# Will this change to a Trainium2 kernel pass its check?

The kernel runs 3 model parts in a row (ast, sdxl, stablelm) on the 8 cores of one Trainium2 chip. It is written with Tile and Bass and kept as a source tree under src/, which a build step joins into one file. The check builds it, runs it in the instruction-level simulator with the race detector on, and compares the outputs with a reference. The source before the change passes.

## The change

~~~diff
--- a/src/schedule.py
+++ b/src/schedule.py
@@ -12,8 +12,7 @@
 from src.sdxl import plan as sdxl_plan
 from src.stablelm import layer as lm
 from src.stablelm import plan as lm_plan
-from src.stablelm.config import OUT
-ROW_ORDER = (0, 2, 1)
+from src.stablelm.output import stores
 def run(tc, ins, outs):
     nc = tc.nc
     k = Core(tc, ins, outs)
@@ -23,6 +22,7 @@
     a = ast_plan.Plan(k)
     s = sdxl_plan.Plan(k, a)
     q = lm_plan.Plan(k, s)
+    rows_out = stores(q, outs[2])
     def late():
         hand_over(k, y0_all, "y0", ranks=(0,))
         hand_over(k, y1_all, "y1", ranks=(0,))
@@ -49,16 +49,15 @@
         lm.norm(k, q)
         sdxl.gather(k, s, y1_all)
         lm.project(k, q)
-    store(tc, outs[1], y1_all)
-    store(tc, outs[0], y0_all)
+    store(tc, outs[1][:, :], y1_all[:TOKENS, :])
+    store(tc, outs[0][:, :], y0_all[:TOKENS, :])
     with section(k, "lm", apart=q.rows):
         lm.attend(k, q)
-        for t in ROW_ORDER:
+        for t, _, _ in rows_out:
             hand_over(k, q.rows[t], f"lm_y{t}", ranks=(0,), eng=nc.gpsimd if t == 1 else nc.scalar)
         k.exchange.drain()
-    for t, queue in zip(ROW_ORDER, (nc.sync, nc.scalar, nc.sync)):
-        first, n = OUT[t]
-        store(tc, outs[2][first : first + n, :], q.rows[t], queue)
+    for t, rows, out in rows_out:
+        store(tc, out, rows, nc.sync if t < 2 else nc.scalar)
     print("loads outside the windows:", k.stream.late)
 def stream_order(k, a, s, q):
     return a.items(k, s.memory_items(k)) + sdxl_plan.weights(k) + lm_plan.weights(k)
@@ -66,5 +65,5 @@
     engines = [mybir.EngineType.SP] + [mybir.EngineType.Activation] * (queue is tc.nc.scalar)
     for arm in tc.SwitchCoreId(engines):
         if rank_of(arm) == 0:
-            (queue or tc.nc.sync).dma_start(out=out[:, :], in_=src[: out.shape[0], :])
+            (queue or tc.nc.sync).dma_start(out=out, in_=src)
 
--- a/src/stablelm/config.py
+++ b/src/stablelm/config.py
@@ -11,7 +11,7 @@
 ROTARY = 8
 EPS = 1e-6
 ROWS = ((0, 128), (128, 64))
-OUT = ((0, 128), (128, 64), (192, 128))
+OUT = ((0, 128, WIDTH), (128, 64, WIDTH), (192, 128, WIDTH // 2), (192, 128, WIDTH // 2))
 Y_WIDTH = 1280
 NEVER = -(2.0**100)
 
--- a/src/stablelm/output.py
+++ b/src/stablelm/output.py
@@ -1,5 +1,5 @@
-from src.common.dims import ALU, DIE
-from src.stablelm.config import OWN_COLS, PAIRS, ROWS
+from src.common.dims import ALU, DIE, P
+from src.stablelm.config import OUT, OWN_COLS, PAIRS, ROWS
 from src.stablelm.weights import chunk
 def share_mix(k, p, b):
     for tally in (k.dve, k.act):
@@ -7,40 +7,48 @@
     k.exchange.send(f"lm_mix{b}", lambda me, to: [(p.mixT[:, b, :], p.mix_all[:, me % DIE, b, :])], distances=range(DIE))
     p.got["lm_mix", b] = k.exchange.got(f"lm_mix{b}")
 def project(k, p):
-    nc, (wide, narrow) = k.nc, k.arena.banks[0:2]
+    nc, banks, half = k.nc, k.arena.banks, OWN_COLS // 2
     tally, mark = p.got["lm_x"]
     for eng in (nc.vector, nc.tensor):
         tally.wait(eng, mark)
     last = (PAIRS - 1, DIE - 1)
-    for t, ((first, n), bank) in enumerate(zip(ROWS, (wide, narrow))):
+    for j, bank in enumerate((banks[0], banks[2])):
+        cols = slice(j * half, (j + 1) * half)
         bank.claim(nc.tensor)
-        if t == 1:
-            nc.tensor.matmul(bank.ap[:n, :OWN_COLS], lhsT=k.ident[:n, :n], rhs=p.xres[:n, t, :], start=True, stop=False)
         for b in range(PAIRS):
             tally, mark = p.got["lm_mix", b]
             tally.wait(nc.tensor, mark)
             for i in range(DIE):
-                lhsT, w, tile = p.mix_all[:, i, b, first : first + n], chunk(k, "o", PAIRS * i + b), t * (i % 2)
-                start = (b, i) in (((0, 0),) if t == 0 else ((0, 1),))
-                stop = (b, i) in ((last,) if t == 0 else (last, (PAIRS - 1, DIE - 2)))
-                ins = nc.tensor.matmul(bank.ap[tile * n : (tile + 1) * n, :OWN_COLS], lhsT=lhsT, rhs=w, start=start, stop=stop)
-        m = k.pe.tick(ins)
-        if t == 0:
-            k.pe.wait(nc.vector, m)
-            other = p.xres[:n, t, :]
-        else:
-            k.pe.wait(nc.scalar, m)
-            k.act.wait(nc.vector, k.act.tick(nc.scalar.copy(p.tail[:n], bank.ap[n : 2 * n, :OWN_COLS])))
-            other = p.tail[:n]
-        m = k.dve.tick(nc.vector.tensor_tensor(p.y[:n, t, :], bank.ap[:n, :OWN_COLS], other, op=ALU.add))
+                lhsT, w = p.mix_all[:, i, b, :P], chunk(k, "o", PAIRS * i + b)[:, cols]
+                ins = nc.tensor.matmul(bank.ap[:, :half], lhsT=lhsT, rhs=w, start=(b, i) == (0, 0), stop=(b, i) == last)
+        k.pe.wait(nc.vector, k.pe.tick(ins))
+        m = k.dve.tick(nc.vector.tensor_tensor(p.y[:, 0, cols], bank.ap[:, :half], p.xres[:, 0, cols], op=ALU.add))
         bank.give(k.dve)
         k.dve.wait(nc.gpsimd, m)
-        send_rows(k, p, t, n)
-def send_rows(k, p, t, n):
-    ex = k.exchange
-    dst = lambda rows, me: p.rows[rows][:, OWN_COLS * (me % DIE) : OWN_COLS * (me % DIE + 1)]
-    for rows, dies in ((t, (0, DIE)), (2, (DIE, 2 * DIE))) if t == 0 else ((t, (0, DIE)),):
-        plan = lambda me, to, rows=rows, dies=dies: [(p.y[:n, t, :], dst(rows, me))] if to == 0 and dies[0] <= me < dies[1] else []
-        ex.send(f"lm_y{rows}", plan, distances=range(*dies))
-        ex.got(f"lm_y{rows}")
+        send_rows(k, p, 2 + j, p.y[:, 0, cols], (DIE, 2 * DIE))
+    send_rows(k, p, 0, p.y[:, 0, :], (0, DIE))
+    (first, n), bank = ROWS[1], banks[1]
+    bank.claim(nc.tensor)
+    nc.tensor.matmul(bank.ap[:n, :OWN_COLS], lhsT=k.ident[:n, :n], rhs=p.xres[:n, 1, :], start=True, stop=False)
+    for b in range(PAIRS):
+        for i in range(DIE):
+            lhsT, w, at = p.mix_all[:, i, b, first : first + n], chunk(k, "o", PAIRS * i + b), i % 2 * n
+            stop = (b, i) in (last, (PAIRS - 1, DIE - 2))
+            ins = nc.tensor.matmul(bank.ap[at : at + n, :OWN_COLS], lhsT=lhsT, rhs=w, start=(b, i) == (0, 1), stop=stop)
+    k.pe.wait(nc.scalar, k.pe.tick(ins))
+    k.act.wait(nc.vector, k.act.tick(nc.scalar.copy(p.tail[:n], bank.ap[n : 2 * n, :OWN_COLS])))
+    m = k.dve.tick(nc.vector.tensor_tensor(p.y[:n, 1, :], bank.ap[:n, :OWN_COLS], p.tail[:n], op=ALU.add))
+    bank.give(k.dve)
+    k.dve.wait(nc.gpsimd, m)
+    send_rows(k, p, 1, p.y[:n, 1, :], (0, DIE))
+def send_rows(k, p, rows, src, dies):
+    cols = src.shape[-1]
+    dst = lambda me: p.rows[rows][:, cols * (me % DIE) : cols * (me % DIE + 1)]
+    k.exchange.send(f"lm_y{rows}", lambda me, to: [(src, dst(me))] if to == 0 and dies[0] <= me < dies[1] else [], distances=range(*dies))
+    k.exchange.got(f"lm_y{rows}")
+def stores(p, out):
+    far = out[OUT[2][0] :, :].rearrange("n (i j c) -> n i j c", i=DIE, j=2)
+    near = [(t, p.rows[t][:, :], out[first : first + n, :]) for t, (first, n, _) in enumerate(OUT[:2])]
+    halves = [(t, p.rows[t][:, :].rearrange("n (i c) -> n i c", i=DIE), far[:, :, t - 2, :]) for t in (2, 3)]
+    return [near[0], halves[0], near[1], halves[1]]
 
--- a/src/stablelm/plan.py
+++ b/src/stablelm/plan.py
@@ -5,7 +5,7 @@
 from src.common.dims import ALU, BF16, DIE, F32, HEAD, P
 from src.common.stream import Entry, rows
 from src.common.tally import Slot, Tally
-from src.stablelm.config import CHUNKS, HEADS, LOCAL, NEVER, OUT, OWN, OWN_COLS, PAIRS, PART, POSITIONS, ROTARY, WIDTH, XN_CHUNKS, Y_WIDTH
+from src.stablelm.config import CHUNKS, HEADS, LOCAL, NEVER, OUT, OWN, OWN_COLS, PAIRS, PART, POSITIONS, ROTARY, XN_CHUNKS, Y_WIDTH
 COLUMN_KEYS = ("g_a", "b_a", "b_q", "b_k", "b_v")
 def weights(k):
     half = CHUNKS // 2
@@ -50,7 +50,7 @@
         self.y = a.shared("lm_y", [P, 2, OWN_COLS], BF16)
         self.tail = a.shared("lm_tail", [HEAD, OWN_COLS], F32)
         self.nmb, self.recs = a.kept("nmb", [P, HEADS, 2], BF16, tag="lm_nmb"), sdxl.maxima[2]
-        self.rows = [k.nc.dram_tensor(f"y2_{t}", [n, WIDTH], BF16) for t, (_, n) in enumerate(OUT)]
+        self.rows = [k.nc.dram_tensor(f"y2_{t}", [n, cols], BF16) for t, (_, n, cols) in enumerate(OUT)]
         scratch = SHARED + SHARED_PLAN["scratch"][0] + 1024
         self.angles = a.put("lm_angles", [P, 2, 3, ROTARY], BF16, scratch)
         self.anglesT = a.put("lm_anglesT", [32, 2, POSITIONS], BF16, scratch + 192)
~~~

## Review

The diff rewrites project and send_rows in src/stablelm/output.py and adds a fourth send named lm_y3, all through k.exchange.send and k.exchange.got. The schedule before the change calls lm.project, lm.attend, hand_over and store: in what order do the sections, the hand_over calls and the drain run, and on which engines?

~~~text
$ cat -n src/schedule.py | sed -n '1,75p'
1	from concourse import mybir
2	from src.ast import layer as ast
3	from src.ast import plan as ast_plan
4	from src.common.chip import rank_of
5	from src.common.consts import identity
6	from src.common.core import Core
7	from src.common.dims import BF16, TOKENS
8	from src.common.norm import NormBuffers
9	from src.common.section import hand_over, section
10	from src.sdxl import layer as sdxl
11	from src.sdxl import memory
12	from src.sdxl import plan as sdxl_plan
13	from src.stablelm import layer as lm
14	from src.stablelm import plan as lm_plan
15	from src.stablelm.config import OUT
16	ROW_ORDER = (0, 2, 1)
17	def run(tc, ins, outs):
18	    nc = tc.nc
19	    k = Core(tc, ins, outs)
20	    k.norm = NormBuffers(k)
21	    y0_all = nc.dram_tensor("y0_all", [TOKENS, 768], BF16)
22	    y1_all = nc.dram_tensor("y1_all", [TOKENS, 1280], BF16)
23	    a = ast_plan.Plan(k)
24	    s = sdxl_plan.Plan(k, a)
25	    q = lm_plan.Plan(k, s)
26	    def late():
27	        hand_over(k, y0_all, "y0", ranks=(0,))
28	        hand_over(k, y1_all, "y1", ranks=(0,))
29	    with section(k, "first", apart=(y0_all, y1_all), late=late):
30	        k.stream.add(stream_order(k, a, s, q))
31	        k.stream.window(9)
32	        a.early.load(nc.scalar)
33	        a.cols.load(nc.scalar)
34	        q.load_table(k)
35	        k.start_warm()
36	        identity(k)
37	        k.norm.start(k)
38	        memory.constants(k, s)
39	        def warm():
40	            k.warm(10, k.arena.banks[5])
41	        def more_loads():
42	            s.cols.load(nc.sync)
43	            q.cols.load(nc.sync)
44	            q.load_angles(k, nc.sync)
45	        stages = [lambda: s.cols.turn(k.arena.banks[6]), *lm_plan.constants(k, q, *k.arena.banks[6:8])]
46	        ast.run(k, a, warm, more_loads, stages, s)
47	        sdxl.attention(k, s, a.y0, a.x_mark, lambda: ast.gather(k, a, y0_all))
48	        sdxl.rest(k, s, a.y0, lambda: lm.clear(k, q), lm.in_mlp(k, q))
49	        lm.norm(k, q)
50	        sdxl.gather(k, s, y1_all)
51	        lm.project(k, q)
52	    store(tc, outs[1], y1_all)
53	    store(tc, outs[0], y0_all)
54	    with section(k, "lm", apart=q.rows):
55	        lm.attend(k, q)
56	        for t in ROW_ORDER:
57	            hand_over(k, q.rows[t], f"lm_y{t}", ranks=(0,), eng=nc.gpsimd if t == 1 else nc.scalar)
58	        k.exchange.drain()
59	    for t, queue in zip(ROW_ORDER, (nc.sync, nc.scalar, nc.sync)):
60	        first, n = OUT[t]
61	        store(tc, outs[2][first : first + n, :], q.rows[t], queue)
62	    print("loads outside the windows:", k.stream.late)
63	def stream_order(k, a, s, q):
64	    return a.items(k, s.memory_items(k)) + sdxl_plan.weights(k) + lm_plan.weights(k)
65	def store(tc, out, src, queue=None):
66	    engines = [mybir.EngineType.SP] + [mybir.EngineType.Activation] * (queue is tc.nc.scalar)
67	    for arm in tc.SwitchCoreId(engines):
68	        if rank_of(arm) == 0:
69	            (queue or tc.nc.sync).dma_start(out=out[:, :], in_=src[: out.shape[0], :])
~~~

The diff calls k.exchange.send and k.exchange.got with one name more, lm_y3, and hand_over with q.rows[t] for each of the four. Where in src/ are hand_over, section and the arena banks defined, and where are they and the exchange used?

~~~text
$ grep -rnE 'def (send|got|drain|hand_over|section|claim|give|wait|tick|share_mix|attend)\b|exchange\.(send|got|drain)|\.banks|hand_over\(' src
src/sdxl/self_attention.py:18:    share(k, p, norm, y0, lambda: k.warm(10, k.arena.banks[1]), buffer=p.hTq)
src/sdxl/self_attention.py:19:    k.warm(1, k.arena.banks[5])
src/sdxl/self_attention.py:31:    k.warm(2, k.arena.banks[5])
src/sdxl/self_attention.py:35:    project(k, p, "sdxl_o", p.mix_in, CHUNKS, PIECES, k.arena.banks[0:4], m, HEADS.late_chunks())
src/sdxl/layer.py:23:    k.exchange.send("y1", lambda me, to: [(p.y1[:, :], y1_all[me * OWN : (me + 1) * OWN, :])] if to == 0 else [])
src/sdxl/layer.py:24:    k.exchange.got("y1")
src/sdxl/mlp.py:31:    share(k, p, norm, p.x, lambda: k.warm(10, k.arena.banks[5]))
src/sdxl/mlp.py:40:    nc, banks = k.nc, k.arena.banks
src/sdxl/mlp.py:71:    k.exchange.send("sums", lambda me, to: moves, distances=(slot,), ends=lambda d: f"sums{d}")
src/sdxl/mlp.py:77:    banks = k.arena.banks[0:4]
src/sdxl/memory.py:18:    nc, banks = k.nc, k.arena.banks
src/sdxl/memory.py:36:    nc, bank = k.nc, k.arena.banks[4]
src/sdxl/memory.py:52:    nc, bank = k.nc, k.arena.banks[5]
src/sdxl/memory.py:63:def send(k, p):
src/sdxl/memory.py:67:    k.exchange.send("memory", lambda me, to: key_moves(p, me) + value_moves(p, me))
src/sdxl/memory.py:68:    p.got["memory"] = k.exchange.got("memory")
src/sdxl/cross_attention.py:10:    ready = layer_norm(k, p.x, EPS, NORM_BANKS, g, b, filler=lambda: k.warm(10, k.arena.banks[5]))
src/sdxl/cross_attention.py:13:    k.warm(1, k.arena.banks[5])
src/sdxl/cross_attention.py:14:    for half, bank in enumerate(k.arena.banks[0:2]):
src/sdxl/cross_attention.py:37:    bank = k.arena.banks[(0, 6)[n % 2]]
src/sdxl/cross_attention.py:52:    nc, bank = k.nc, k.arena.banks[7]
src/sdxl/cross_attention.py:70:        bank = k.arena.banks[2 + half]
src/sdxl/cross_attention.py:86:        bank = k.arena.banks[4 + half]
src/sdxl/cross_attention.py:102:    nc, bank = k.nc, k.arena.banks[6]
src/sdxl/cross_attention.py:123:    warm = lambda n: k.warm(n, k.arena.banks[1])
src/sdxl/cross_attention.py:145:    project(k, p, "sdxl_co", p.mix_in, CHUNKS, PIECES, k.arena.banks[0:4], xb_mark)
src/schedule.py:27:        hand_over(k, y0_all, "y0", ranks=(0,))
src/schedule.py:28:        hand_over(k, y1_all, "y1", ranks=(0,))
src/schedule.py:40:            k.warm(10, k.arena.banks[5])
src/schedule.py:45:        stages = [lambda: s.cols.turn(k.arena.banks[6]), *lm_plan.constants(k, q, *k.arena.banks[6:8])]
src/schedule.py:57:            hand_over(k, q.rows[t], f"lm_y{t}", ranks=(0,), eng=nc.gpsimd if t == 1 else nc.scalar)
src/schedule.py:58:        k.exchange.drain()
src/common/norm.py:50:    banks = [k.arena.banks[i] for i in (6, 7, 4, 3)]
src/common/section.py:6:def section(k, name, apart=(), also=(), late=lambda: None):
src/common/section.py:19:def hand_over(k, tensor, name, ranks=range(CORES), eng=None):
src/common/arena.py:97:        self.banks = [Slot(self.psum[:, i, :]) for i in range(8)]
src/common/mlp.py:5:        self.eps, self.gain, self.shift, self.banks = eps, gain, shift, banks
src/common/mlp.py:21:    p.h_ready = layer_norm(k, x, c.eps, c.banks, c.gain, c.shift, out=out, filler=filler, **c.layer_norm)
src/common/mlp.py:37:    nc, banks = k.nc, k.arena.banks
src/common/tally.py:6:    def tick(self, ins, by=1):
(84 lines in all)
~~~

The schedule shows lm.project at line 51 of src/schedule.py as the last call in the body of the section first, and lm.attend, hand_over and drain in the section lm, with hand_over at lines 19 on of src/common/section.py. What does hand_over wait on, and how does section handle the apart tensors?

~~~text
$ cat -n src/common/section.py | sed -n '1,45p'
1	from contextlib import contextmanager
2	from src.common.dims import CORES
3	from src.common.chip import ARMS, rank_of
4	from src.common.tally import Tally
5	@contextmanager
6	def section(k, name, apart=(), also=(), late=lambda: None):
7	    fin = Tally(k.tc, f"done_{name}")
8	    done = {(fin.sem, 1): [t[:] for t in [*k.arena.placed, *also] if t not in apart] + [k.arena.psum[:]]}
9	    k.section_done = done
10	    with k.tc.tile_critical(name=name, done=done):
11	        pool = k.nc.gpsimd
12	        for t in [*k.arena.placed, *also, *(t for t in apart if t not in k.arena.placed)]:
13	            pool.clobber_nop([pool.lower_ap(t[:])])
14	        yield
15	        for tally in (k.pe, k.act, k.dve, k.pool):
16	            tally.wait(pool, tally.at)
17	        pool.sem_inc(fin.sem, 1)
18	        late()
19	def hand_over(k, tensor, name, ranks=range(CORES), eng=None):
20	    eng, arrived = eng or k.nc.gpsimd, k.exchange.arrived(name)
21	    fin = Tally(k.tc, f"handed_{name}")
22	    for arm in eng.switch_core_id(n=ARMS):
23	        if rank_of(arm) in ranks:
24	            eng.wait_ge(arrived.sem, arrived.at)
25	    eng.sem_inc(fin.sem, 1)
26	    k.section_done[fin.sem, 1] = [tensor[:]]
~~~

The schedule calls k.exchange.drain at line 58 of src/schedule.py, and the diff sends through k.exchange.send; the grep pattern showed no line of the class itself in its first 40 lines. Does src/common/exchange.py give each send its own semaphore?

~~~text
$ cat -n src/common/exchange.py | sed -n '1,75p'
1	from concourse import bass
2	from src.common.chip import ARMS, ENGINES, FAR, NEAR, place_of, rank_of
3	from src.common.dims import CORES, DIE
4	from src.common.tally import Tally
5	PORTS = 32
6	class Exchange:
7	    def __init__(self, k):
8	        self.k, self.nc = k, k.nc
9	        self.arrivals, self.departures = {}, {}
10	        self.due = {}
11	    def arrived(self, name):
12	        if name not in self.arrivals:
13	            self.arrivals[name] = Tally(self.k.tc, f"arrived_{name}")
14	        return self.arrivals[name]
15	    def sent(self, name):
16	        if name not in self.departures:
17	            self.departures[name] = Tally(self.k.tc, f"sent_{name}")
18	        return self.departures[name]
19	    def send(self, name, plan, distances=range(CORES), ends=None):
20	        ends = ends or (lambda d: name)
21	        near, far = [d for d in distances if d < DIE], [d for d in distances if d >= DIE]
22	        if far:
23	            groups = ((NEAR, near), (FAR, far))
24	        elif len(near) > 1 and near[0] < 2:
25	            groups = ((NEAR, near[0::2]), (FAR, near[1::2]))
26	        else:
27	            groups = ((NEAR | FAR, near),)
28	        width = ENGINES * (3 - len(groups))
29	        for d in distances:
30	            self.arrived(ends(d))
31	            self.due[ends(d)] = self.due.get(ends(d), 0) + width
32	        counts, idle = set(), []
33	        for arm in self.nc.gpsimd.switch_core_id(n=ARMS):
34	            me = rank_of(arm)
35	            transfers = []
36	            for mask, group in groups:
37	                pieces = []
38	                for d in group:
39	                    moves = plan(me, me ^ d)
40	                    end = dict(write_sem=self.arrived(ends(d)).sem, **place_of(arm, me ^ d))
41	                    moves = [m for src, dst in moves for m in cut(src, dst)]
42	                    if mask == FAR:
43	                        moves = moves[len(moves) // 2 :] + moves[: len(moves) // 2]
44	                    pieces += [([src], [bass.Dst(dst, **end)]) for src, dst in moves]
45	                if pieces:
46	                    transfers.append(bass.RemoteDMATransfer(dma_engine_mask=mask, pieces=pieces))
47	            if transfers:
48	                self.nc.gpsimd.remote_dma_fused(transfers, local_sem=self.sent(name).sem)
49	                counts.add(width * len(transfers))
50	            else:
51	                idle.append(rank_of(arm))
52	        assert len(counts) == 1, (name, counts)
53	        if idle:
54	            for arm in self.nc.gpsimd.switch_core_id(n=ARMS):
55	                if rank_of(arm) in idle:
56	                    self.nc.gpsimd.sem_inc(self.sent(name).sem, max(counts))
57	        self.sent(name).expect(counts.pop())
58	    def got(self, name):
59	        return self.arrived(name), self.arrived(name).expect(self.due.pop(name))
60	    def drain(self, *names):
61	        for name, tally in self.departures.items():
62	            if not names or name in names:
63	                tally.wait(self.nc.gpsimd, tally.at)
64	def cut(src, dst):
65	    side = dst if "SB" in str(dst.space) else src
66	    first, n = side.start_partition(), side.shape[0]
67	    edges = [0] + [e for e in range(1, n) if (first + e) % PORTS == 0] + [n]
68	    return [(src[a:z], dst[a:z]) for a, z in zip(edges, edges[1:])]
~~~

The grep placed tick at line 6 of src/common/tally.py, and the diff relies on claim and give of banks and on dve.wait and pe.wait. What do wait, tick, claim and give do, and does a wait that was already met get skipped?

~~~text
$ cat -n src/common/tally.py | sed -n '1,60p'
1	class Tally:
2	    def __init__(self, tc, name):
3	        self.sem = tc.alloc_semaphore(name)
4	        self.at = 0
5	        self.seen = {}
6	    def tick(self, ins, by=1):
7	        ins.then_inc(self.sem, by)
8	        self.at += by
9	        return self.at
10	    def expect(self, by):
11	        self.at += by
12	        return self.at
13	    def wait(self, eng, mark):
14	        if mark > self.seen.get(eng.engine, 0):
15	            eng.wait_ge(self.sem, mark)
16	            self.seen[eng.engine] = mark
17	class Slot:
18	    def __init__(self, ap):
19	        self.ap = ap
20	        self.credits = []
21	    def claim(self, eng):
22	        for tally, mark in self.credits:
23	            tally.wait(eng, mark)
24	        self.credits = []
25	    def give(self, tally, mark=None):
26	        self.credits.append((tally, tally.at if mark is None else mark))
~~~

The schedule runs lm.project before lm.attend at lines 51 and 55 of src/schedule.py, and the diff replaces the project of src/stablelm/output.py. Which banks, engines and marks did the old version use, and which guards did its sends carry?

~~~text
$ cat -n src/stablelm/output.py | sed -n '1,46p'
1	from src.common.dims import ALU, DIE
2	from src.stablelm.config import OWN_COLS, PAIRS, ROWS
3	from src.stablelm.weights import chunk
4	def share_mix(k, p, b):
5	    for tally in (k.dve, k.act):
6	        tally.wait(k.nc.gpsimd, tally.at)
7	    k.exchange.send(f"lm_mix{b}", lambda me, to: [(p.mixT[:, b, :], p.mix_all[:, me % DIE, b, :])], distances=range(DIE))
8	    p.got["lm_mix", b] = k.exchange.got(f"lm_mix{b}")
9	def project(k, p):
10	    nc, (wide, narrow) = k.nc, k.arena.banks[0:2]
11	    tally, mark = p.got["lm_x"]
12	    for eng in (nc.vector, nc.tensor):
13	        tally.wait(eng, mark)
14	    last = (PAIRS - 1, DIE - 1)
15	    for t, ((first, n), bank) in enumerate(zip(ROWS, (wide, narrow))):
16	        bank.claim(nc.tensor)
17	        if t == 1:
18	            nc.tensor.matmul(bank.ap[:n, :OWN_COLS], lhsT=k.ident[:n, :n], rhs=p.xres[:n, t, :], start=True, stop=False)
19	        for b in range(PAIRS):
20	            tally, mark = p.got["lm_mix", b]
21	            tally.wait(nc.tensor, mark)
22	            for i in range(DIE):
23	                lhsT, w, tile = p.mix_all[:, i, b, first : first + n], chunk(k, "o", PAIRS * i + b), t * (i % 2)
24	                start = (b, i) in (((0, 0),) if t == 0 else ((0, 1),))
25	                stop = (b, i) in ((last,) if t == 0 else (last, (PAIRS - 1, DIE - 2)))
26	                ins = nc.tensor.matmul(bank.ap[tile * n : (tile + 1) * n, :OWN_COLS], lhsT=lhsT, rhs=w, start=start, stop=stop)
27	        m = k.pe.tick(ins)
28	        if t == 0:
29	            k.pe.wait(nc.vector, m)
30	            other = p.xres[:n, t, :]
31	        else:
32	            k.pe.wait(nc.scalar, m)
33	            k.act.wait(nc.vector, k.act.tick(nc.scalar.copy(p.tail[:n], bank.ap[n : 2 * n, :OWN_COLS])))
34	            other = p.tail[:n]
35	        m = k.dve.tick(nc.vector.tensor_tensor(p.y[:n, t, :], bank.ap[:n, :OWN_COLS], other, op=ALU.add))
36	        bank.give(k.dve)
37	        k.dve.wait(nc.gpsimd, m)
38	        send_rows(k, p, t, n)
39	def send_rows(k, p, t, n):
40	    ex = k.exchange
41	    dst = lambda rows, me: p.rows[rows][:, OWN_COLS * (me % DIE) : OWN_COLS * (me % DIE + 1)]
42	    for rows, dies in ((t, (0, DIE)), (2, (DIE, 2 * DIE))) if t == 0 else ((t, (0, DIE)),):
43	        plan = lambda me, to, rows=rows, dies=dies: [(p.y[:n, t, :], dst(rows, me))] if to == 0 and dies[0] <= me < dies[1] else []
44	        ex.send(f"lm_y{rows}", plan, distances=range(*dies))
45	        ex.got(f"lm_y{rows}")
~~~

Those lines showed a tally of its own per send name in src/common/exchange.py lines 11 to 18, that claim waits only on credits left by give, and that old project used banks 0 and 1 while the new one also claims bank 2. Attention was named by lm.attend at line 55 of src/schedule.py: which banks does src/stablelm/attention.py use, and does it give them?

~~~text
$ cat -n src/stablelm/attention.py | sed -n '1,80p'
1	from src.common.dims import ACTF, ALU, AXIS, BF16, HEAD, SCALE
2	from src.stablelm.config import HEADS, LOCAL, PAIRS, PART
3	from src.stablelm.heads import rotate
4	from src.stablelm.output import share_mix
5	CHUNKS = ((0, 0), (LOCAL, PART), (288, 0), (480, 0))
6	def score(k, p, h, t):
7	    nc, bank = k.nc, k.arena.banks[(0, 1, 5)[(2 * h + t) % 3]]
8	    k.dve.wait(nc.tensor, p.sums[PAIRS + h // 2])
9	    bank.claim(nc.tensor)
10	    q, near = p.Q[:, h, t * PART : (t + 1) * PART], (t + 1) * PART
11	    nc.tensor.matmul(bank.ap[:PART, :near], lhsT=q, rhs=p.K[:, h, :near], start=True, stop=False)
12	    nc.tensor.matmul(bank.ap[:PART, near - PART : near], lhsT=k.ident[:, :PART], rhs=p.masks[:, 0, :PART], start=False, stop=True)
13	    tally, mark = p.got["lm_K"]
14	    tally.wait(nc.tensor, mark)
15	    ins = nc.tensor.matmul(bank.ap[:PART, near : near + LOCAL], lhsT=q, rhs=p.K_far[:, h, :], start=True, stop=True)
16	    k.pe.wait(nc.vector, k.pe.tick(ins))
17	    k.dve.tick(nc.vector.tensor_reduce(p.nmb[:PART, h, t : t + 1], bank.ap[:PART, : near + LOCAL], axis=AXIS.X, op=ALU.max, negate=True))
18	    bank.give(k.dve)
19	    p.maxima[h] = k.dve.at
20	def row(k, p, h):
21	    nc = k.nc
22	    bank = k.arena.banks[7]
23	    k.dve.wait(nc.tensor, p.maxima[h])
24	    bank.claim(nc.tensor)
25	    out = bank.ap[HEAD : HEAD + 1]
26	    for t in range(2):
27	        ins = nc.tensor.matmul(out[:, t * PART : (t + 1) * PART], lhsT=p.nmb[:PART, h, t : t + 1], rhs=k.ident[:PART, :PART], start=True, stop=True)
28	    k.pe.wait(nc.scalar, k.pe.tick(ins))
29	    p.rows_done[h] = k.act.tick(nc.scalar.copy(p.Q[HEAD : HEAD + 1, h, :], out[:, :LOCAL]))
30	    bank.give(k.act)
31	def probs(k, p, h):
32	    nc, pt = k.nc, p.PT[h % 2]
33	    k.act.wait(nc.tensor, p.rows_done[h])
34	    q, ident, mask = p.Q[:, h, :], k.ident[:, :PART], p.masks[:, 1, :PART]
35	    near, far = k.arena.banks[2 + h % 2], k.arena.banks[4]
36	    near.claim(nc.tensor)
37	    nc.tensor.matmul(near.ap[:PART, :LOCAL], lhsT=p.K[:, h, :PART], rhs=q, start=True, stop=False)
38	    nc.tensor.matmul(near.ap[:PART, :PART], lhsT=ident, rhs=mask, start=False, stop=True)
39	    last = near.ap[:PART, LOCAL : LOCAL + PART]
40	    nc.tensor.matmul(last, lhsT=p.K[:, h, PART:], rhs=q[:, PART:], start=True, stop=False)
41	    ins = nc.tensor.matmul(last, lhsT=ident, rhs=mask, start=False, stop=True)
42	    k.pe.wait(nc.scalar, k.pe.tick(ins))
43	    pt.claim(nc.scalar)
44	    n = LOCAL + PART
45	    k.act.tick(nc.scalar.activation(pt.ap[:PART, :n], near.ap[:PART, :n], ACTF.Exp, scale=SCALE))
46	    near.give(k.act)
47	    far.claim(nc.tensor)
48	    for c in range(2):
49	        ins = nc.tensor.matmul(far.ap[:PART, c * LOCAL : (c + 1) * LOCAL], lhsT=p.K_far[:, h, c * PART : (c + 1) * PART], rhs=q, start=True, stop=True)
50	    k.pe.wait(nc.scalar, k.pe.tick(ins))
51	    p.probs_done[h] = k.act.tick(nc.scalar.activation(pt.ap[:PART, n : n + 2 * LOCAL], far.ap[:PART, : 2 * LOCAL], ACTF.Exp, scale=SCALE))
52	    far.give(k.act)
53	def values(k, p, h):
54	    nc, width = k.nc, HEAD + 1
55	    k.act.wait(nc.tensor, p.probs_done[h])
56	    bank, pt = k.arena.banks[6], p.PT[h % 2]
57	    bank.claim(nc.tensor)
58	    if h == 0:
59	        tally, mark = p.got["lm_V"]
60	        tally.wait(nc.tensor, mark)
61	    for t in range(2):
62	        out = bank.ap[:PART, (2 * (h % 2) + t) * width : (2 * (h % 2) + t + 1) * width]
63	        chunks = [n for n in range(4) if n != 1 or t == 1]
64	        for n in chunks:
65	            col = CHUNKS[n][0] + t * PART - CHUNKS[n][1]
66	            v = (p.V, p.V_far)[n // 2][:, n % 2, h, :width]
67	            ins = nc.tensor.matmul(out, lhsT=pt.ap[:, col : col + PART], rhs=v, start=n == 0, stop=n == chunks[-1])
68	    m = k.pe.tick(ins)
69	    pt.give(k.pe)
70	    if h % 2 == 0:
71	        return
72	    k.pe.wait(nc.vector, m)
73	    b = h // 2
74	    src = bank.ap[:PART, : 4 * width].rearrange("t (h q e) -> t h q e", h=2, q=2)
75	    rec = p.recs[:PART, b % 2, :].rearrange("t (h q) -> t h q", h=2)
76	    k.dve.wait(nc.vector, k.dve.tick(nc.vector.reciprocal(rec, src[:, :, :, HEAD])))
77	    for side in range(2):
78	        wide = rec[:, side, :].unsqueeze(2).to_broadcast([PART, 2, HEAD])
79	        k.dve.tick(nc.vector.tensor_tensor(p.mix[:PART, :, 2 * b + side, :], src[:, side, :, :HEAD], wide, op=ALU.mult))
80	    bank.give(k.dve)
~~~

Open hazards are bank 2 taken without a credit, a width mismatch between OWN_COLS halves and the row tensors, a short output, and a semaphore pool that ends. Which lines of src/ bind OWN_COLS, WIDTH, TOKENS, xres and lm_y?

~~~text
$ grep -rnE 'OWN_COLS|\bWIDTH =|^TOKENS|TOKENS =|^DIE|^P\b|def chunk|xres|lm_y|import .*(attend|project)|p\.tail|p\.y\b|lm_x"' src
src/main.py:3:DIE = ("core_b", "hbm")
src/sdxl/self_attention.py:4:from src.common.residual import project
src/sdxl/config.py:2:WIDTH = 1280
src/sdxl/layer.py:1:from src.common.attend import attend
src/sdxl/cross_attention.py:3:from src.common.residual import project
src/schedule.py:57:            hand_over(k, q.rows[t], f"lm_y{t}", ranks=(0,), eng=nc.gpsimd if t == 1 else nc.scalar)
src/common/arena.py:63:    lm_xres=(3840, 2048),
src/common/arena.py:77:    lm_y=(46976, 2048),
src/common/dims.py:2:P = 128
src/common/dims.py:4:DIE = 4
src/common/dims.py:5:TOKENS = 768
src/ast/config.py:3:WIDTH = 768
src/ast/layer.py:4:from src.common.attend import attend
src/ast/attention.py:5:from src.common.residual import project
src/stablelm/config.py:1:WIDTH = 2048
src/stablelm/config.py:8:OWN_COLS = 512
src/stablelm/output.py:2:from src.stablelm.config import OWN_COLS, PAIRS, ROWS
src/stablelm/output.py:11:    tally, mark = p.got["lm_x"]
src/stablelm/output.py:18:            nc.tensor.matmul(bank.ap[:n, :OWN_COLS], lhsT=k.ident[:n, :n], rhs=p.xres[:n, t, :], start=True, stop=False)
src/stablelm/output.py:26:                ins = nc.tensor.matmul(bank.ap[tile * n : (tile + 1) * n, :OWN_COLS], lhsT=lhsT, rhs=w, start=start, stop=stop)
src/stablelm/output.py:30:            other = p.xres[:n, t, :]
src/stablelm/output.py:33:            k.act.wait(nc.vector, k.act.tick(nc.scalar.copy(p.tail[:n], bank.ap[n : 2 * n, :OWN_COLS])))
src/stablelm/output.py:34:            other = p.tail[:n]
src/stablelm/output.py:35:        m = k.dve.tick(nc.vector.tensor_tensor(p.y[:n, t, :], bank.ap[:n, :OWN_COLS], other, op=ALU.add))
src/stablelm/output.py:41:    dst = lambda rows, me: p.rows[rows][:, OWN_COLS * (me % DIE) : OWN_COLS * (me % DIE + 1)]
src/stablelm/output.py:43:        plan = lambda me, to, rows=rows, dies=dies: [(p.y[:n, t, :], dst(rows, me))] if to == 0 and dies[0] <= me < dies[1] else []
src/stablelm/output.py:44:        ex.send(f"lm_y{rows}", plan, distances=range(*dies))
src/stablelm/output.py:45:        ex.got(f"lm_y{rows}")
src/stablelm/inputs.py:5:from src.stablelm.config import EPS, OWN, OWN_COLS, Y_WIDTH
src/stablelm/inputs.py:34:        while done < OWN_COLS:
src/stablelm/inputs.py:35:            col = (OWN_COLS * (to % DIE) + done) % Y_WIDTH
src/stablelm/inputs.py:36:            n = min(OWN_COLS - done, Y_WIDTH - col)
src/stablelm/inputs.py:38:                out.append((p.x_odd[row : row + c, col : col + n], p.xres[q : q + c, chunk, done : done + n]))
src/stablelm/inputs.py:41:    ex.send("lm_x", plan, distances=range(DIE))
src/stablelm/inputs.py:42:    p.got["lm_x"] = ex.got("lm_x")
src/stablelm/plan.py:8:from src.stablelm.config import CHUNKS, HEADS, LOCAL, NEVER, OUT, OWN, OWN_COLS, PAIRS, PART, POSITIONS, ROTARY, WIDTH, XN_CHUNKS, Y_WIDTH
src/stablelm/plan.py:34:        self.wv = a.shared("lm_wv", [P, XN_CHUNKS, OWN_COLS], BF16)
src/stablelm/plan.py:35:        self.wk, self.wk_last = a.kept("wide", [P, XN_CHUNKS - 1, OWN_COLS], BF16, tag="lm_wk"), a.kept("onehot", [P, OWN_COLS], BF16, tag="lm_wk9")
src/stablelm/plan.py:37:        self.xres = a.shared("lm_xres", [P, 2, OWN_COLS], BF16)
src/stablelm/plan.py:50:        self.y = a.shared("lm_y", [P, 2, OWN_COLS], BF16)
(42 lines in all)
~~~

Attention lines 35 and 46 showed bank 2 given to k.act after the exponent read, so the claim has a credit; OWN_COLS is 512 and WIDTH 2048. Old project read only the last mix_all columns after its first add; new j=1 rereads all leading ones. Where are mix_all and tail placed, and who calls project?

~~~text
$ grep -rnE 'lm_mix|mix_all|lm_tail|\bproject\(|output\.|import output|attend\(|outs\b|def chunk|"o"|lm_o|alloc_semaphore|POSITIONS =|PAIRS =|OUT =' src
src/main.py:34:def tile_stack_ast_sdxl_stablelm_kernel(tc, ins, outs):
src/main.py:35:    run(tc, ins, outs)
src/sdxl/self_attention.py:35:    project(k, p, "sdxl_o", p.mix_in, CHUNKS, PIECES, k.arena.banks[0:4], m, HEADS.late_chunks())
src/sdxl/layer.py:14:    attend(k, p, HEADS, window=39, before=lambda: memory.spread_values(k, p), gelu=False)
src/sdxl/plan.py:17:    for key in ("o", "cq", "co"):
src/sdxl/cross_attention.py:145:    project(k, p, "sdxl_co", p.mix_in, CHUNKS, PIECES, k.arena.banks[0:4], xb_mark)
src/schedule.py:17:def run(tc, ins, outs):
src/schedule.py:19:    k = Core(tc, ins, outs)
src/schedule.py:51:        lm.project(k, q)
src/schedule.py:52:    store(tc, outs[1], y1_all)
src/schedule.py:53:    store(tc, outs[0], y0_all)
src/schedule.py:55:        lm.attend(k, q)
src/schedule.py:61:        store(tc, outs[2][first : first + n, :], q.rows[t], queue)
src/common/arena.py:76:    lm_mixT=(45440, 1536),
src/common/arena.py:78:    lm_mix_all=(49920, 6144),
src/common/arena.py:79:    lm_tail=(57600, 2048),
src/common/arena.py:83:    lm_mix=(62208, 2048),
src/common/core.py:7:    def __init__(self, tc, ins, outs):
src/common/core.py:8:        self.tc, self.nc, self.ins, self.outs = tc, tc.nc, ins, outs
src/common/tally.py:3:        self.sem = tc.alloc_semaphore(name)
src/common/attend.py:4:def attend(k, p, heads, window, before=None, gelu=True, v_bias=None):
src/common/residual.py:4:def project(k, p, layer, lhs, chunks, pieces, banks, xb_mark, late=()):
src/ast/layer.py:33:        attend(k, p, HEADS, window=(22, 27)[i], v_bias=v_bias)
src/ast/plan.py:26:        out += [Entry(f"ast{i}_{key}", CHUNKS, rows(of(key), 0, CHUNKS)) for key in ("v", "o", "up", "down")]
src/ast/attention.py:22:    project(k, p, f"ast{i}_o", p.mix_in, CHUNKS, PIECES, k.arena.banks[0:2], m)
src/stablelm/config.py:4:POSITIONS = 320
src/stablelm/config.py:10:PAIRS = HEADS // 2
src/stablelm/config.py:14:OUT = ((0, 128), (128, 64), (192, 128))
src/stablelm/output.py:7:    k.exchange.send(f"lm_mix{b}", lambda me, to: [(p.mixT[:, b, :], p.mix_all[:, me % DIE, b, :])], distances=range(DIE))
src/stablelm/output.py:8:    p.got["lm_mix", b] = k.exchange.got(f"lm_mix{b}")
src/stablelm/output.py:9:def project(k, p):
src/stablelm/output.py:20:            tally, mark = p.got["lm_mix", b]
src/stablelm/output.py:23:                lhsT, w, tile = p.mix_all[:, i, b, first : first + n], chunk(k, "o", PAIRS * i + b), t * (i % 2)
src/stablelm/layer.py:3:from src.stablelm import output
src/stablelm/layer.py:53:def project(k, p):
src/stablelm/layer.py:59:def attend(k, p):
src/stablelm/layer.py:61:    output.project(k, p)
src/stablelm/plan.py:38:        self.mix_all = a.shared("lm_mix_all", [P, DIE, PAIRS, LOCAL], BF16)
src/stablelm/plan.py:46:        self.mix = a.shared("lm_mix", [P, 2, HEADS, HEAD], BF16)
src/stablelm/plan.py:48:        self.mixT = a.shared("lm_mixT", [P, PAIRS, LOCAL], BF16)
(45 lines in all)
~~~

The grep placed lm_y at byte 46976 with 2048 bytes and lm_xres at 3840 in src/common/arena.py lines 63 and 77. The tile p.y is now written by halves while a second product still reads mix_all and the weights. Which tiles share bytes with lm_y, and where does mix_all lie?

~~~text
$ cat -n src/common/arena.py | sed -n '38,100p'
38	    PT1=(20096, 4608),
39	    mixT=(24704, 2304),
40	    mixn0=(27008, 384),
41	    mixn1=(27392, 384),
42	    ast_hT=(49920, 4608),
43	    sdxl_hTq=(54528, 7680),
44	    scratch=(30336, 2304),
45	    KTc=(33280, 2560),
46	    Vs=(27776, 2560),
47	    Vc=(35840, 3840),
48	    mem=(57600, 4096),
49	    memT=(62208, 4096),
50	    q2=(7680, 3840),
51	    PTc=(39680, 3840),
52	    mix_tok=(27904, 2560),
53	    hT_all=(49920, 7680),
54	    sdxl_part=(21760, 7680),
55	    ast_hid=(39680, 4608),
56	    ast_part=(44288, 4608),
57	    ast_sums=(62208, 4608),
58	    sums_in=(39680, 10240),
59	    hid=(57600, 7680),
60	    act0=(65280, 768),
61	    act1=(66048, 768),
62	    lm_hT=(0, 3840),
63	    lm_xres=(3840, 2048),
64	    lm_K=(5888, 3072),
65	    lm_V=(8960, 2112),
66	    lm_K_far=(11520, 3072),
67	    lm_V_far=(14592, 2112),
68	    lm_Q=(16704, 3072),
69	    lm_wv=(29440, 10240),
70	    lm_t0=(39680, 768),
71	    lm_t1=(40448, 768),
72	    lm_spun0=(41216, 768),
73	    lm_spun1=(41984, 768),
74	    lm_PT0=(42752, 1344),
75	    lm_PT1=(44096, 1344),
76	    lm_mixT=(45440, 1536),
77	    lm_y=(46976, 2048),
78	    lm_mix_all=(49920, 6144),
79	    lm_tail=(57600, 2048),
80	    lm_raw_k=(57600, 1536),
81	    lm_raw_q=(59136, 1536),
82	    lm_vT=(60672, 1536),
83	    lm_mix=(62208, 2048),
84	    lm_x_odd=(64256, 2560),
85	)
86	SHARED_BYTES = 66816
87	TOTAL = SHARED + SHARED_BYTES
88	class Arena:
89	    def __init__(self, nc):
90	        self.nc = nc
91	        base = nc.alloc_sbuf_tensor("arena", [P, TOTAL // 4], F32)
92	        self.start = nc.sbuf_base - TOTAL if nc.sbuf_base >= TOTAL else 0
93	        self.base = base
94	        self.placed = []
95	        self.ring = self.put("ring", [P, RING // 2], BF16, 0)
96	        self.psum = nc.alloc_psum_tensor("psum", [P, 8, BANK], F32)
97	        self.banks = [Slot(self.psum[:, i, :]) for i in range(8)]
98	    def put(self, name, shape, dtype, offset):
99	        t = self.nc.alloc_sbuf_tensor_at(name, list(shape), dtype, offset=self.start + offset)
100	        self.placed.append(t)
~~~

Line 13 and line 17 of src/common/exchange.py and line 21 of src/common/section.py each allocate a semaphore per name, so lm_y3 costs three more. What does lib/concourse say of the size of the semaphore pool, and how does it compare overlapping DRAM accesses?

~~~text
$ grep -rnE 'def (alloc_semaphore|remote_dma_fused|overlaps?|_overlap\w*|may_overlap|clobber_nop|tile_critical)|[Oo]ut of semaphores|NUM_SEM\w* *=|num_semaphores|free_semaphores|max_outstanding' lib/concourse
(library or docs, not printed)
~~~

In the arena lines lm_y ends at 46976 + 2048 = 49024, below lm_mix_all at 49920 and lm_tail at 57600; ast_part (44288, 4608) and sums_in (39680, 10240) share bytes with it. The lib lines gave no pool size or overlap rule; both stay open. Do the lines of src/ show how chunk returns o weights, and whether the first two layers use all 768 rows that the diff stores?

~~~text
$ grep -rnE 'TOKENS|me \* OWN|rank \* OWN|def chunk|return .*(ring|stream|chunk)|^OWN|valid|pad' src
src/sdxl/config.py:4:OWN_BLOCKS = 10
src/sdxl/config.py:7:OWN_KV = 160
src/sdxl/layer.py:23:    k.exchange.send("y1", lambda me, to: [(p.y1[:, :], y1_all[me * OWN : (me + 1) * OWN, :])] if to == 0 else [])
src/schedule.py:7:from src.common.dims import BF16, TOKENS
src/schedule.py:21:    y0_all = nc.dram_tensor("y0_all", [TOKENS, 768], BF16)
src/schedule.py:22:    y1_all = nc.dram_tensor("y1_all", [TOKENS, 1280], BF16)
src/common/dims.py:5:TOKENS = 768
src/common/dims.py:6:OWN = TOKENS // CORES
src/common/stream.py:93:    return w[first * P : (first + chunks) * P, col : col + cols].rearrange("(c p) m -> p c m", p=P)
src/common/residual.py:14:        return tokens_major(k, out, lhs, w, these, col, cols, start=0 in numbers, stop=chunks - 1 in numbers)
src/ast/config.py:5:OWN_BLOCKS = 6
src/ast/layer.py:44:    k.exchange.send("y0", lambda me, to: [(p.y0[:, :], y0_all[me * OWN : (me + 1) * OWN, :])] if to == 0 else [])
src/ast/plan.py:11:OWN_HEADS = HEADS.units * HEAD
src/stablelm/config.py:5:OWN = 48
src/stablelm/config.py:8:OWN_COLS = 512
src/stablelm/weights.py:5:def chunk(k, name, c, eng=None):
src/stablelm/weights.py:6:    return k.stream.use(f"lm_{name}{c // HALF}", eng)[:, c % HALF, :]
src/stablelm/weights.py:12:    return chunk(k, name, c)
~~~

Lines 5 and 6 of src/stablelm/weights.py show chunk slicing a stream tile into two dimensions, so a column slice of it is legal; stream.use itself was not read. The lines show y0_all and y1_all with TOKENS = 768 rows, but not the length of outs[0] and outs[1]. Does the changed kernel pass the check?

## Verdict

1. Change: the first 128 rows are projected in two 256-column halves in banks 0 and 2; the far die sends each half under lm_y2 or lm_y3, then the near die sends lm_y0 and lm_y1. 2. Bank 2: attention.py:46 gives it to k.act after the read at line 45. Closed. 3. p.y: gpsimd waits for each half's add before its send, and for the second half before lm_y0 reads both. The second add writes other columns than lm_y2 reads. lm_y ends at 46976 + 2048 = 49024, below mix_all at 49920 (arena.py:77-78), which j=1 rereads. Closed. 4. Counts: exchange.py:11-18 and section.py:21 give lm_y3 its own tallies; got collects each due, and drain waits for each departure. Closed. 5. Order: gpsimd issues all four sends before hand_over and drain; the scalar engine's tail copy precedes its hand_over waits, since lm.attend comes first. No cycle seen. 6. Columns: the far view places half j of rank i at 512*i + 256*j, matching cols and the row tensors of 1024 columns. Closed. 7. Open: the semaphore pool, stream.use with a third pass, overlap treatment of the interleaved stores, and output lengths against TOKENS. The interleaved stores weigh most; their elements are disjoint, and they likely come out clean.

Forecast: passes.

## The check

~~~text
tile_stack_ast_sdxl_stablelm.py: 38 modules, 2466 lines
Relative error of output 0 in the simulator: 3.972e-03
Relative error of output 1 in the simulator: 4.804e-03
Relative error of output 2 in the simulator: 5.097e-03
1 passed
~~~

## What the pass rests on

The run passed with error 5.097e-03 on output 2, so the four open points did not fire. The likely load-bearing wait is k.dve.wait on gpsimd before send_rows, per the diff. What do the library lines say of how a read of bytes written through another tensor is reported?

~~~text
$ grep -rnE 'potentially conflicting with|[Uu]ninitialized|class RaceCondition|RaceCondition\(|clobber_nop' lib/concourse
(library or docs, not printed)
~~~

The share_mix lines of the old src/stablelm/output.py put waits on k.dve and k.act before the sends of lm_mix. Which other lines of src/ make gpsimd wait on a tally, so that removing the wait in project would leave the reads of p.y with no other cover?

~~~text
$ grep -rnE 'wait\((k\.)?(nc\.)?(k\.nc\.)?(gpsimd|pool)' src
src/sdxl/layer.py:22:    k.dve.wait(k.nc.gpsimd, p.x_mark)
src/sdxl/mlp.py:29:    tally.wait(k.nc.gpsimd, mark)
src/sdxl/mlp.py:64:                    tally.wait(nc.gpsimd, tally.at)
src/sdxl/memory.py:6:        k.pool.wait(nc.gpsimd, k.pool.at)
src/sdxl/memory.py:13:    k.pe.wait(nc.gpsimd, k.pe.at)
src/sdxl/memory.py:15:        k.pool.wait(nc.gpsimd, k.pool.at)
src/sdxl/memory.py:65:    tally.wait(k.nc.gpsimd, mark)
src/sdxl/memory.py:66:    k.act.wait(k.nc.gpsimd, p.v_own_mark)
src/common/norm.py:28:    k.dve.wait(nc.gpsimd, k.dve.tick(V.tensor_scalar(rs, var, eps, None, ALU.add)))
src/common/norm.py:29:    k.pool.wait(nc.gpsimd, k.pool.at)
src/common/section.py:16:            tally.wait(pool, tally.at)
src/common/mlp.py:23:        tally.wait(nc.gpsimd, tally.at)
src/common/consts.py:5:    k.pool.wait(nc.gpsimd, m)
src/common/consts.py:66:    k.pe.wait(nc.gpsimd, k.pe.at)
src/common/consts.py:67:    k.pool.wait(nc.gpsimd, k.pool.at)
src/common/attend.py:11:            tally.wait(nc.gpsimd, tally.at)
src/common/qkv.py:30:                tally.wait(pool, mark)
src/common/qkv.py:46:        tally.wait(k.nc.gpsimd, tally.at)
src/ast/layer.py:43:    k.dve.wait(k.nc.gpsimd, p.x_mark)
src/ast/mlp.py:50:            tally.wait(nc.gpsimd, tally.at)
src/stablelm/output.py:6:        tally.wait(k.nc.gpsimd, tally.at)
src/stablelm/output.py:27:        k.dve.wait(nc.gpsimd, m)
src/stablelm/output.py:42:    k.dve.wait(nc.gpsimd, m)
src/stablelm/layer.py:12:    k.pe.wait(nc.gpsimd, k.pe.at)
src/stablelm/layer.py:20:    k.pool.wait(nc.gpsimd, k.pool.at)
src/stablelm/inputs.py:12:        tally.wait(nc.gpsimd, tally.at)
src/stablelm/inputs.py:31:    k.act.wait(nc.gpsimd, k.act.at)
src/stablelm/plan.py:110:        k.pool.wait(k.nc.gpsimd, k.pool.at)
src/stablelm/heads.py:61:    k.act.wait(nc.gpsimd, ready)
src/stablelm/heads.py:66:        k.dve.wait(nc.gpsimd, p.sums[-2])
src/stablelm/heads.py:93:        tally.wait(pool, tally.at)
~~~

The changed output.py now holds the passing version. Which lines stand between the add of each half and its send, and what else on gpsimd lies between them?

~~~text
$ cat -n src/stablelm/output.py | sed -n '1,56p'
1	from src.common.dims import ALU, DIE, P
2	from src.stablelm.config import OUT, OWN_COLS, PAIRS, ROWS
3	from src.stablelm.weights import chunk
4	def share_mix(k, p, b):
5	    for tally in (k.dve, k.act):
6	        tally.wait(k.nc.gpsimd, tally.at)
7	    k.exchange.send(f"lm_mix{b}", lambda me, to: [(p.mixT[:, b, :], p.mix_all[:, me % DIE, b, :])], distances=range(DIE))
8	    p.got["lm_mix", b] = k.exchange.got(f"lm_mix{b}")
9	def project(k, p):
10	    nc, banks, half = k.nc, k.arena.banks, OWN_COLS // 2
11	    tally, mark = p.got["lm_x"]
12	    for eng in (nc.vector, nc.tensor):
13	        tally.wait(eng, mark)
14	    last = (PAIRS - 1, DIE - 1)
15	    for j, bank in enumerate((banks[0], banks[2])):
16	        cols = slice(j * half, (j + 1) * half)
17	        bank.claim(nc.tensor)
18	        for b in range(PAIRS):
19	            tally, mark = p.got["lm_mix", b]
20	            tally.wait(nc.tensor, mark)
21	            for i in range(DIE):
22	                lhsT, w = p.mix_all[:, i, b, :P], chunk(k, "o", PAIRS * i + b)[:, cols]
23	                ins = nc.tensor.matmul(bank.ap[:, :half], lhsT=lhsT, rhs=w, start=(b, i) == (0, 0), stop=(b, i) == last)
24	        k.pe.wait(nc.vector, k.pe.tick(ins))
25	        m = k.dve.tick(nc.vector.tensor_tensor(p.y[:, 0, cols], bank.ap[:, :half], p.xres[:, 0, cols], op=ALU.add))
26	        bank.give(k.dve)
27	        k.dve.wait(nc.gpsimd, m)
28	        send_rows(k, p, 2 + j, p.y[:, 0, cols], (DIE, 2 * DIE))
29	    send_rows(k, p, 0, p.y[:, 0, :], (0, DIE))
30	    (first, n), bank = ROWS[1], banks[1]
31	    bank.claim(nc.tensor)
32	    nc.tensor.matmul(bank.ap[:n, :OWN_COLS], lhsT=k.ident[:n, :n], rhs=p.xres[:n, 1, :], start=True, stop=False)
33	    for b in range(PAIRS):
34	        for i in range(DIE):
35	            lhsT, w, at = p.mix_all[:, i, b, first : first + n], chunk(k, "o", PAIRS * i + b), i % 2 * n
36	            stop = (b, i) in (last, (PAIRS - 1, DIE - 2))
37	            ins = nc.tensor.matmul(bank.ap[at : at + n, :OWN_COLS], lhsT=lhsT, rhs=w, start=(b, i) == (0, 1), stop=stop)
38	    k.pe.wait(nc.scalar, k.pe.tick(ins))
39	    k.act.wait(nc.vector, k.act.tick(nc.scalar.copy(p.tail[:n], bank.ap[n : 2 * n, :OWN_COLS])))
40	    m = k.dve.tick(nc.vector.tensor_tensor(p.y[:n, 1, :], bank.ap[:n, :OWN_COLS], p.tail[:n], op=ALU.add))
41	    bank.give(k.dve)
42	    k.dve.wait(nc.gpsimd, m)
43	    send_rows(k, p, 1, p.y[:n, 1, :], (0, DIE))
44	def send_rows(k, p, rows, src, dies):
45	    cols = src.shape[-1]
46	    dst = lambda me: p.rows[rows][:, cols * (me % DIE) : cols * (me % DIE + 1)]
47	    k.exchange.send(f"lm_y{rows}", lambda me, to: [(src, dst(me))] if to == 0 and dies[0] <= me < dies[1] else [], distances=range(*dies))
48	    k.exchange.got(f"lm_y{rows}")
49	def stores(p, out):
50	    far = out[OUT[2][0] :, :].rearrange("n (i j c) -> n i j c", i=DIE, j=2)
51	    near = [(t, p.rows[t][:, :], out[first : first + n, :]) for t, (first, n, _) in enumerate(OUT[:2])]
52	    halves = [(t, p.rows[t][:, :].rearrange("n (i c) -> n i c", i=DIE), far[:, :, t - 2, :]) for t in (2, 3)]
53	    return [near[0], halves[0], near[1], halves[1]]
~~~

Lines 27 and 42 of src/stablelm/output.py are the two gpsimd waits in project; the library lines named RaceCondition and a check_uninitialized_reads option. Between add and send of a half, line 27 is the wait on the add. Does taking it away fail the run, and by which check?

Line 27 of src/stablelm/output.py makes gpsimd wait until the vector engine's add has written each half of p.y, so that lm_y2, lm_y3 and lm_y0 send finished rows. The earlier dve waits in share_mix (lines 5 and 6) reach only marks before the adds, and lm_y1's wait at line 42 comes after these sends. Without line 27, gpsimd can start the sends straight after the last lm_mix send, while the products still run; they should read bytes of lm_y that the add has not written.

~~~diff
--- a/src/stablelm/output.py
+++ b/src/stablelm/output.py
@@ -24,7 +24,6 @@
         k.pe.wait(nc.vector, k.pe.tick(ins))
         m = k.dve.tick(nc.vector.tensor_tensor(p.y[:, 0, cols], bank.ap[:, :half], p.xres[:, 0, cols], op=ALU.add))
         bank.give(k.dve)
-        k.dve.wait(nc.gpsimd, m)
         send_rows(k, p, 2 + j, p.y[:, 0, cols], (DIE, 2 * DIE))
     send_rows(k, p, 0, p.y[:, 0, :], (0, DIE))
     (first, n), bank = ROWS[1], banks[1]
~~~

Bad read: the simulator should stop at an early send of p.y, most likely lm_y2 or lm_y0, because the lm_y bytes are uninitialized or last written through another tensor, before the race detector reports.

~~~text
tile_stack_ast_sdxl_stablelm.py: 38 modules, 2465 lines
E   concourse.bass_interp.WorkerFailure: Worker process crashed during simulation: 2 (exit code 1), 3 (exit code 1), 4 (exit code 1), 5 (exit code 1), 6 (exit code 1), 7 (exit code 1), 8 (exit code 1)
E   Worker 2 raised RuntimeError: Attempt to read data for sbuf tensor timed_kernel/lm_y_187 (id: 100) accessed memory that's potentially conflicting with
E     - timed_kernel/sums_in_154 (debug: Some(OpDebugInfo(OpDebugInfoData { op_name: None, tensorizer_id: None, filename: Some("tile_stack_ast_sdxl_stablelm.py"), lineno: Some(230), bass_funcname: Some("common_arena__Arena.put"), kernel_name: Some("test_tile_stack_ast_sdxl_stablelm:timed_kernel"), 
E    [len(self.mem_ids) = 104]
E   caused by RuntimeError: in instruction I-22716: OpDebugInfo(OpDebugInfoData { op_name: None, tensorizer_id: None, filename: Some("tile_stack_ast_sdxl_stablelm.py"), lineno: Some(293), bass_funcname: Some("common_exchange__Exchange.send"), kernel_name: Some("test_tile_stack_ast_sdxl_stablelm:timed_kernel"), 
E   (The other workers' errors are in this exception's `raised`, and on stderr.)
1 failed
~~~

## Why

In src/stablelm/output.py the changed project lets the vector engine add each column half of the first 128 rows into p.y (tile lm_y). Line 27 makes gpsimd wait on that add's k.dve mark before send_rows; lm_y0, sent after the loop, so follows both adds. With this wait the changed kernel passed. Without it, worker 2 stopped in a send, on a read of lm_y potentially conflicting with sums_in, which overlaps lm_y in src/common/arena.py (lines 58 and 77). That run bears out the wait, but uncovers lm_y2, lm_y3 and lm_y0 together and does not separate them; no run isolates the bank 2 claim, the lm_y3 tallies or the interleaved stores. In these runs, sends of p.y held where gpsimd waited for the add that filled it, and failed where the loop's wait was gone.

Read before the verdict: src/schedule.py:1-75, src/common/section.py:1-45, src/common/exchange.py:1-75, src/common/tally.py:1-60, src/stablelm/output.py:1-46, src/stablelm/attention.py:1-80, src/common/arena.py:38-100.
